# Will this change to a Trainium2 kernel pass its check?

The kernel runs 3 model parts in a row (mamba780, stable3, mt5d) on the 8 cores of one Trainium2 chip. It is written with Tile and Bass and kept as a source tree under src/, which a build step joins into one file. The check builds it, runs it in the instruction-level simulator with the race detector on, and compares the outputs with a reference. The source before the change passes.

## The change

~~~diff
--- a/src/schedule.py
+++ b/src/schedule.py
@@ -24,15 +24,16 @@
     with g.section("mamba in"):
         at.x = g.stream.vectors("m_x", nc.scalar, [(m.x, m.x[:], ins["mamba780_x"][:, :])])
         at.early = g.stream.vectors("m_early", nc.scalar, m_load.early(m, ins))
-        at.rows = g.stream.vectors("rows", nc.scalar, g.vectors.loads)
         at.pid = nc.sync.partition_id()
-        at.late = g.stream.vectors("m_late", nc.sync, m_load.late(m, ins, at.pid))
         at.w_pair = g.stream.vectors("m_pair", nc.sync, m_load.pair(m, ins))
         m_load.gate(g, m, ins, at)
+        at.late = g.stream.vectors("m_late", nc.sync, m_load.late(m, ins, at.pid))
+        at.rows = g.stream.vectors("rows", nc.sync, g.vectors.loads)
         m_load.weights(g, m, ins, at, at.pid)
         s_load.cache(g, s.k, ins["stable3_k_past"], range(1))
         g.stream.vectors("s_vectors", nc.sync, s_load.vectors(s, ins))
         s_load.cache(g, s.k, ins["stable3_k_past"], range(1, 12))
+        s_load.projections(g, s, ins)
         switch(g, LOG_EXP)
         at.ready = consts.build(g)
         at.cleared = links.clear(g, m)
@@ -56,47 +57,39 @@
         switch(g, LOG_EXP)
     x.deal(m.every[:].bitcast(INT32), m.mine[:].bitcast(INT32), "R p S c -> S p R c")
     with g.section("turn a"):
-        s_load.head_weights(g, s, ins, at.pid)
-        s_load.rest_weights(g, s, ins, at.pid)
-        t_load.heads(g, ins, at.pid, ("w_q", "w_k", "w_v"), (t.wq, t.wk, t.wv))
-        turns.turn("ADADADADADADAD")
+        turns.turn("ADADADADADADADAD")
     with g.section("mamba out"):
         finish.finish(g, m, at)
     x.gather(m.y0[:], m.y[:], "R p c -> S p R c")
     nc.gpsimd.dma_start(out=by_core(outs[0][:, :]), in_=m.y0[:])
     with g.section("turn b"):
-        turns.turn("ADADADA")
+        turns.turn("ADADADADADADAD")
 def stable(g, m, s, t, at, x, ins, outs, turns):
     nc = g.nc
     with g.section("attention"):
         own = s_load.residual(g, s, m.y0, nc.gpsimd.partition_id())
         s_norm.stats(g, s, at, m.y0)
-        nc.sync.wait_ge(g.dve.sem, at.arrived)
-        weights = s_load.projections(g, s, ins)
-        turns.turn("DA")
         s_norm.norm(g, s, at, m.y0)
-        turns.turn("ADA")
-        project.project(g, s, at, range(0, 1), weights)
-        turns.turn("DA")
-        project.project(g, s, at, range(1, 2), weights)
-        turns.turn("DA")
-        project.project(g, s, at, range(2, 5), weights)
+        project.project(g, s, at)
         v_loads = s_load.cache(g, s.v, ins["stable3_v_past"], range(8))
         nc.sync.wait_ge(*own)
         nc.sync.wait_ge(g.pe.sem, at.h_read)
         v_loads += s_load.cache(g, s.v, ins["stable3_v_past"], range(8, 12))
+        s_load.head_weights(g, s, ins, at.pid)
+        t_load.heads(g, ins, at.pid, ("w_q", "w_k", "w_v"), (t.wq, t.wk, t.wv))
+        s_load.rest_weights(g, s, ins, at.pid)
         values.clear(g, s, at)
         project.turn(g, s, at, 0)
         queries.queries(g, s, at)
-        scores.scores(g, s, at, turns, 0)
+        scores.scores(g, s, at, 0)
         scored = [at.scored]
         project.turn(g, s, at, 1)
         project.product(g, s, at)
         softmax.new_scores(g, s, at)
         scores.rows(g, s, at, 0, scored[0])
-        scores.scores(g, s, at, turns, 1)
+        scores.scores(g, s, at, 1)
         scored.append(at.scored)
-        scores.scores(g, s, at, turns, 2)
+        scores.scores(g, s, at, 2)
         softmax.powers(g, s, at, 0)
         scores.rows(g, s, at, 1, scored[1])
         softmax.weights(g, s, at, 0)
--- a/src/stable3/keys.py
+++ b/src/stable3/keys.py
@@ -3,20 +3,16 @@
 from src.stable3 import config as c
 class Keys:
     def __init__(self, g, p):
-        self.g, self.p, self.count, self.free, self.turned, self.open = g, p, 0, [None, None], {}, None
-        self.tickets = {}
+        self.g, self.p, self.count, self.free, self.open = g, p, 0, [None, None], None
     def turn(self, engines, warm_bank=None):
         g = self.g
         nc, pe, act, dve = g.nc, g.pe, g.act, g.dve
         if self.open is not g.open:
-            self.open, self.free, self.turned = g.open, [None, None], {}
+            self.open, self.free = g.open, [None, None]
         start = self.count // c.TURNS
         for letter in engines:
             tile, at = self.p.k[self.count // c.TURNS], self.count % c.TURNS
             flat = tile[:, 1024 * at:1024 * at + 1024]
-            for load in {0: (2 * (self.count // c.TURNS),), 2: (2 * (self.count // c.TURNS) + 1,)}.get(at, ()):
-                if load in self.tickets:
-                    nc.tensor.wait_ge(*self.tickets[load])
             side = self.count % 2
             ps = g.arena.bank(6 + side, BF16)
             if self.free[side]:
@@ -28,7 +24,7 @@
                 warm(g, warm_bank, 2)
             count, engine, copy = (act, nc.scalar, nc.scalar.copy) if letter == "A" else (dve, nc.vector, nc.vector.tensor_copy)
             engine.wait_ge(pe.sem, done)
-            self.free[side] = self.turned[letter] = count.sem, count.up(copy(flat, ps))
+            self.free[side] = count.sem, count.up(copy(flat, ps))
             self.count += 1
         g.finished(g.consts.ident, g.arena.pairs[3], *self.p.k[start:-(-self.count // c.TURNS)])
 
--- a/src/stable3/load.py
+++ b/src/stable3/load.py
@@ -9,13 +9,10 @@
             loads.append((p.turn, p.turn[:, i, c.ROT * s:c.ROT * (s + 1)], get(name)[0:1, :].to_broadcast([c.B, c.ROT])))
     return loads
 def projections(g, p, ins):
-    tickets = []
     for i, tile in enumerate(p.w):
-        tickets.append([])
         for j, name in enumerate(("w_q", "w_k", "w_v")):
             rows = ins["stable3_" + name].rearrange("(p k) c -> p k c", k=c.KT)[:, c.GROUP * i:c.GROUP * (i + 1), :]
-            tickets[i].append(g.stream.load(tile, tile[:, j], rows))
-    return tickets
+            g.stream.load(tile, tile[:, j], rows)
 def cache(g, tiles, source, loads=range(2 * c.PAIRS // c.IN_TILE)):
     tickets = []
     for first in (c.IN_LOAD * i for i in loads):
--- a/src/stable3/project.py
+++ b/src/stable3/project.py
@@ -1,21 +1,17 @@
 from concourse import mybir
 from src.stable3 import config as c
 Act, Alu, Axis = mybir.ActivationFunctionType, mybir.AluOpType, mybir.AxisListType
-def project(g, p, at, groups, tickets):
+def project(g, p, at):
     nc, pe, act, dve = g.nc, g.pe, g.act, g.dve
-    if 0 in groups:
-        nc.tensor.wait_ge(dve.sem, at.ht_dve)
-        nc.tensor.wait_ge(act.sem, at.ht_act)
-    for kt in range(c.GROUP * groups.start, c.GROUP * groups.stop):
-        if kt % c.GROUP == 0:
-            for ticket in tickets[kt // c.GROUP]:
-                nc.tensor.wait_ge(*ticket)
+    nc.tensor.wait_ge(dve.sem, at.ht_dve)
+    nc.tensor.wait_ge(act.sem, at.ht_act)
+    for kt in range(c.KT):
         tile = p.w[kt // c.GROUP]
         for i in range(3):
             last = nc.tensor.matmul(g.arena.bank(2 + i)[:c.B, :c.OWN], p.ht[:, kt, :], tile[:, i, kt % c.GROUP, :],
                                     start=kt == 0, stop=kt == c.KT - 1)
     at.qkv = pe.up(last)
-    g.finished(p.ht, *p.w[groups.start:groups.stop], *g.arena.pairs[1:3])
+    g.finished(p.ht, *p.w, *g.arena.pairs[1:3])
 def turn(g, p, at, i):
     nc, pe, act, dve = g.nc, g.pe, g.act, g.dve
     ps = g.arena.bank(2 + i)[:c.B, :c.OWN].rearrange("p (h e) -> p h e", h=c.HEADS)
--- a/src/stable3/scores.py
+++ b/src/stable3/scores.py
@@ -1,8 +1,8 @@
 from src.stable3 import config as c
-def scores(g, p, at, keys, n):
+def scores(g, p, at, n):
     nc, pe, dve = g.nc, g.pe, g.dve
     banks = g.arena.pairs[n % 2]
-    for ready in [*at.qb.values(), *keys.turned.values()]:
+    for ready in at.qb.values():
         nc.tensor.wait_ge(*ready)
     if n == 1:
         nc.tensor.wait_ge(dve.sem, at.turned)
~~~

## Review

The diff moves loads between queues and sections in src/schedule.py, and drops waits in keys.py and scores.py. What is the whole order of sections, loads and key turns in src/schedule.py around the changed hunks?

~~~text
$ cat -n src/schedule.py | sed -n '1,80p'
1	from types import SimpleNamespace
2	from concourse import mybir
3	import concourse.bass as bass
4	from src.common import consts
5	from src.common.clock import warm
6	from src.common.tables import EXP_TANH, LOG_EXP, switch
7	from src.mamba780 import conv, decay, finish, gate, links, mix
8	from src.mamba780 import load as m_load
9	from src.mamba780 import norm as m_norm
10	from src.mt5d import add_out, cross_attention, forward, own_attention, prepare, source
11	from src.mt5d import load as t_load
12	from src.mt5d import norm as t_norm
13	from src.stable3 import config as sc
14	from src.stable3 import keys, masks, out, project, queries, scores, softmax, values
15	from src.stable3 import load as s_load
16	from src.stable3 import norm as s_norm
17	Engine = mybir.EngineType
18	ORDERED = {Engine.PE, Engine.Activation, Engine.DVE, Engine.Pool}
19	INT32 = mybir.dt.int32
20	def by_core(columns):
21	    return columns.rearrange("t (r c) -> t r c", r=8)
22	def mamba(g, m, s, t, at, x, ins, outs, turns):
23	    nc = g.nc
24	    with g.section("mamba in"):
25	        at.x = g.stream.vectors("m_x", nc.scalar, [(m.x, m.x[:], ins["mamba780_x"][:, :])])
26	        at.early = g.stream.vectors("m_early", nc.scalar, m_load.early(m, ins))
27	        at.rows = g.stream.vectors("rows", nc.scalar, g.vectors.loads)
28	        at.pid = nc.sync.partition_id()
29	        at.late = g.stream.vectors("m_late", nc.sync, m_load.late(m, ins, at.pid))
30	        at.w_pair = g.stream.vectors("m_pair", nc.sync, m_load.pair(m, ins))
31	        m_load.gate(g, m, ins, at)
32	        m_load.weights(g, m, ins, at, at.pid)
33	        s_load.cache(g, s.k, ins["stable3_k_past"], range(1))
34	        g.stream.vectors("s_vectors", nc.sync, s_load.vectors(s, ins))
35	        s_load.cache(g, s.k, ins["stable3_k_past"], range(1, 12))
36	        switch(g, LOG_EXP)
37	        at.ready = consts.build(g)
38	        at.cleared = links.clear(g, m)
39	        queries.clear(g, s)
40	        masks.masks(g, s, at)
41	        conv.diagonals(g, m, at, range(3, 5), at.early, 7)
42	        m_norm.norm(g, m, at)
43	        decay.steps(g, m, at)
44	        switch(g, EXP_TANH)
45	        conv.diagonals(g, m, at, range(0, 3), at.late, 6)
46	        at.pair = conv.conv(g, m, at, m.w_pair, at.w_pair, (3, 2), (4, 5))
47	        decay.fade(g, m, at)
48	        at.vectors = g.vectors.turn(g, at.rows, 7)
49	        gate.gate(g, m, at)
50	        links.links(g, m, at)
51	        conv.skips(g, m, at)
52	        at.val = conv.conv(g, m, at, m.w_val, at.w_val, (0, 3), (6, 7))
53	        links.weighted(g, m, at)
54	        mix.mix(g, m, at)
55	        mix.parts(g, m, at)
56	        switch(g, LOG_EXP)
57	    x.deal(m.every[:].bitcast(INT32), m.mine[:].bitcast(INT32), "R p S c -> S p R c")
58	    with g.section("turn a"):
59	        s_load.head_weights(g, s, ins, at.pid)
60	        s_load.rest_weights(g, s, ins, at.pid)
61	        t_load.heads(g, ins, at.pid, ("w_q", "w_k", "w_v"), (t.wq, t.wk, t.wv))
62	        turns.turn("ADADADADADADAD")
63	    with g.section("mamba out"):
64	        finish.finish(g, m, at)
65	    x.gather(m.y0[:], m.y[:], "R p c -> S p R c")
66	    nc.gpsimd.dma_start(out=by_core(outs[0][:, :]), in_=m.y0[:])
67	    with g.section("turn b"):
68	        turns.turn("ADADADA")
69	def stable(g, m, s, t, at, x, ins, outs, turns):
70	    nc = g.nc
71	    with g.section("attention"):
72	        own = s_load.residual(g, s, m.y0, nc.gpsimd.partition_id())
73	        s_norm.stats(g, s, at, m.y0)
74	        nc.sync.wait_ge(g.dve.sem, at.arrived)
75	        weights = s_load.projections(g, s, ins)
76	        turns.turn("DA")
77	        s_norm.norm(g, s, at, m.y0)
78	        turns.turn("ADA")
79	        project.project(g, s, at, range(0, 1), weights)
80	        turns.turn("DA")
~~~

That read showed the order of sections and loads through line 80; the old tree issues projections inside "attention" after a wait on at.arrived, the new one inside "mamba in". The diff uses g.section, g.finished and g.open; what does src/common/section.py wait for when a section opens and closes?

~~~text
$ cat -n src/common/section.py | sed -n '1,60p'
1	class Count:
2	    def __init__(self, tc, name):
3	        self.sem, self.n = tc.alloc_semaphore(name), 0
4	    def up(self, instruction):
5	        instruction.then_inc(self.sem, 1)
6	        self.n += 1
7	        return self.n
8	class Program:
9	    def __init__(self, tc, arena, consts, vectors, stream):
10	        self.tc, self.nc, self.arena, self.consts, self.vectors, self.stream = tc, tc.nc, arena, consts, vectors, stream
11	        self.pe, self.act, self.dve, self.pool = (Count(tc, n) for n in ("pe", "act", "dve", "pool"))
12	        self.open = None
13	    def section(self, name):
14	        return Section(self, name)
15	    def finished(self, *tensors):
16	        for count in (self.pe, self.act, self.dve, self.pool):
17	            if count.n:
18	                self.open.done.setdefault((count.sem, count.n), []).extend(t[:] for t in tensors)
19	class Section:
20	    def __init__(self, program, name):
21	        self.program, self.done = program, {}
22	        self.guard = program.tc.tile_critical(name=name, done=self.done)
23	    def __enter__(self):
24	        p = self.program
25	        for count in (p.pe, p.act, p.dve, p.pool):
26	            count.n = 0
27	        p.open = self
28	        p.stream.enter(self.done)
29	        self.guard.__enter__()
30	        return self
31	    def __exit__(self, *error):
32	        self.program.open = None
33	        return self.guard.__exit__(*error)
~~~

Each section resets the four engine counts, calls p.stream.enter with its done map, and enters tile_critical; finished adds tensors to that map. How does the stream behind g.stream.load and g.stream.vectors pick queues, count tickets and record which tiles a load fills?

~~~text
$ cat -n src/common/stream.py | sed -n '1,60p'
1	DEPTH = 8
2	class Stream:
3	    def __init__(self, tc):
4	        self.tc, self.nc = tc, tc.nc
5	        self.ring = [tc.alloc_semaphore(f"load{i}") for i in range(DEPTH)]
6	        self.counts, self.issued, self.done = [0] * DEPTH, 0, None
7	        self.flight = DEPTH
8	    def enter(self, done):
9	        self.counts, self.done = [0] * DEPTH, done
10	    def load(self, tensor, out, source):
11	        slot = self.issued % DEPTH
12	        sem = self.ring[slot]
13	        if self.counts[slot]:
14	            self.nc.sync.wait_ge(sem, self.counts[slot])
15	        before = (self.issued - self.flight) % DEPTH
16	        if self.flight < DEPTH and self.counts[before]:
17	            self.nc.sync.wait_ge(self.ring[before], self.counts[before])
18	        self.nc.sync.dma_start(out=out, in_=source).then_inc(sem, 16)
19	        self.issued += 1
20	        self.counts[slot] += 16
21	        self.done[(sem, self.counts[slot])] = [tensor[:]]
22	        return sem, self.counts[slot]
23	    def vectors(self, name, engine, loads, *sources):
24	        sem, count = self.tc.alloc_semaphore(name), 16 * len(loads)
25	        for _, out, source in loads:
26	            engine.dma_start(out=out, in_=source).then_inc(sem, 16)
27	        self.done[(sem, count)] = [t[:] for t in {id(t): t for t in [*sources, *(t for t, _, _ in loads)]}.values()]
28	        return sem, count
~~~

Stream.load puts its DMA on nc.sync; the done map names the filled tile. The diff's s_load.projections fills p.w, passed as s; where does the plan of stable3 place w and k, and what shares their bytes?

~~~text
$ cat -n src/stable3/plan.py | sed -n '1,60p'
1	from src.common.arena import BF16, F32
2	from src.stable3 import config as c
3	class Plan:
4	    def __init__(self, r):
5	        def take(region, name, shape, dtype):
6	            tensor = region.take("s_" + name, shape, dtype)
7	            setattr(self, name, tensor)
8	        keys, values, first, second, third = (x.again() for x in (r.keys, r.values, r.first, r.second, r.third))
9	        self.k = [keys.take(f"s_k{i}", [128, c.IN_TILE * c.ROW], BF16) for i in range(c.PAIRS // c.IN_TILE)]
10	        self.v = [values.take(f"s_v{i}", [128, c.IN_TILE * c.ROW], BF16) for i in range(c.PAIRS // c.IN_TILE)]
11	        self.w = [third.take(f"s_w{i}", [128, 3, c.GROUP, c.OWN], BF16) for i in range(c.KT // c.GROUP)]
12	        take(first, "wo_head", [c.HEAD, 32, c.HEAD_OUT], BF16)
13	        take(first, "wo_rest", [c.HEAD, 32, c.REST_OUT], BF16)
14	        take(r.values.again(49920), "h", [128, c.D], BF16)
15	        take(second, "every", [c.HEAD, 32 * c.B + 32], BF16)
16	        for name, shape, dtype in (
17	            ("gb", [128, 2, c.KT], BF16), ("gain", [128, 2, c.KT], F32), ("turn", [c.B, 2, 2 * c.ROT], BF16),
18	            ("sums", [128, 3], F32), ("weights", [128, 3], F32), ("mean", [128, 1], F32), ("sq", [128, 2], F32), ("var", [128, 1], F32),
19	            ("log", [128, 1], F32), ("rstd", [128, 1], F32),
20	            ("ht", [128, c.KT, c.B], BF16), ("q", [c.B, c.HEADS, 2 * c.PAD + c.HEAD], BF16), ("k_new", [c.B, c.HEADS, c.HEAD], BF16), ("straight", [c.B, 2, c.HEADS, 2 * c.ROT], F32), ("swap", [c.B, 2, c.HEADS, 2, c.ROT], F32),
21	            ("v_new", [c.B, c.OWN], BF16), ("s_new", [c.B, c.HEADS], F32),
22	            ("new", [128, c.THIRDS], F32), ("top", [128, c.THIRDS], F32), ("shift_by", [128, c.THIRDS], F32), ("total", [128, c.THIRDS], F32),
23	            ("p_new", [128, c.THIRDS], F32), ("inverse", [128, c.THIRDS], F32),
24	            ("by_seq", [c.B, 2, 16], F32),
25	            ("third", [c.B, c.THIRDS], F32),
26	            ("by_pair", [128, 16, 2], F32),
27	            ("by_head", [128, 2, 2], F32),
28	            ("by_side", [128, 2], F32),
29	            ("x_head", [c.B, c.HEAD_OUT], BF16), ("x_rest", [c.B, c.REST_OUT], BF16),
30	        ):
31	            take(r.rest, name, shape, dtype)
32	        work = r.third.again()
33	        for name, shape, dtype in (
34	            ("product", [c.B, c.HEADS, c.HEAD], F32), ("s_spread", [c.B, 2, 2, 16, 2], F32), ("qb", [128, 12, c.HEADS, c.B], BF16),
35	            ("mask", [128, c.LOW, 2, 16], F32), ("st", [128, c.THIRDS, c.SPAN], F32), ("e", [128, c.THIRDS, c.SPAN], BF16), ("p", [128, c.THIRDS, c.SPAN], BF16),
36	            ("pb", [128, c.THIRDS, c.LOW, c.IN_THIRD, 2 * c.HEADS], BF16), ("p_spread", [128, c.THIRDS, 32], F32),
37	            ("new_diag", [c.B, c.HEADS, c.B], BF16), ("mix", [c.HEAD, c.HEADS, c.B], BF16),
38	            ("y_head", [c.B, c.HEAD_OUT], BF16), ("y_rest", [c.B, c.REST_OUT], BF16),
39	        ):
40	            take(work, name, shape, dtype)
41	        self.spare = work
42	        self.gaps = [second, first, r.rest]
~~~

The tiles w0 on start in a view of r.third, wo_head and wo_rest in r.first, and the work list with product, qb and mask also begins on r.third.again(). Open hazards: w loaded early over live mamba or mask bytes, lost ticket waits in project.py, lost turned waits in scores.py. The diff's mamba code uses m; what does src/mamba780/plan.py put in third, first and second?

~~~text
$ cat -n src/mamba780/plan.py | sed -n '1,60p'
1	from src.common.arena import BF16, F32
2	from src.mamba780 import config as c
3	class Plan:
4	    def __init__(self, r):
5	        self.tensors = []
6	        work = r.values.again()
7	        def take(region, name, shape, dtype):
8	            tensor = region.take("m_" + name, shape, dtype, self.tensors)
9	            setattr(self, name, tensor)
10	        first, second = r.first.again(), r.second.again()
11	        take(first, "w_pair", [128, c.KT, 256], BF16)
12	        take(first, "w_val", [128, c.KT, c.OWN], BF16)
13	        take(first, "w_z", [128, c.KT, c.OWN], BF16)
14	        take(second, "w_o", [128, c.TILES, c.D], BF16)
15	        for name, shape, dtype in (
16	            ("x", [128, c.D], BF16), ("x_own", [128, c.OUT], BF16), ("w_dt", [128, c.KT, c.HEADS], BF16),
17	            ("g_a", [128, c.KT], BF16), ("skip", [128, c.HEADS], BF16),
18	            ("dt_bias", [128, c.HEADS], BF16), ("a_log", [128, c.HEADS], BF16), ("taps", [c.TAPS, 5 * 128], BF16),
19	            ("xt", [128, c.KT, 128], BF16), ("junk", [128, c.D], BF16), ("ssq", [128, 1], F32), ("rstd", [128, 1], F32),
20	            ("log", [128, 1], F32), ("rdiag", [128, 128], F32), ("rb", [128, 128], F32),
21	            ("z", [128, c.HEADS], F32), ("z_abs", [128, c.HEADS], F32), ("z_exp", [128, c.HEADS], F32), ("z_log", [128, c.HEADS], F32),
22	            ("dt", [128, c.HEADS], F32), ("ea", [128, c.HEADS], F32), ("adt", [128, c.HEADS], F32),
23	            ("adt_up", [128, c.HEADS, 128], F32), ("fade", [128, c.HEADS, 128], BF16),
24	            ("taps_t", [128, 5 * c.TAPS], F32), ("tap_diag", [128, 5, c.TAPS, 128], BF16), ("skip_diag", [128, c.TILES, 128], BF16),
25	            ("wide", [128, 5, 3 + 128], BF16), ("tanh", [128, 5, 128], F32), ("ut", [128, 5, 128], BF16),
26	            ("gm", [128, 128], BF16), ("link", [128, c.HEADS, 128], BF16), ("vd", [128, c.HEADS, 128], BF16),
27	            ("gate", [128, c.TILES, 128], F32), ("gate_tanh", [128, c.TILES, 128], F32), ("sg", [128, c.TILES, 128], F32),
28	            ("sgo", [128, c.TILES, 128], F32), ("m", [128, c.TILES, 128], BF16), ("mg", [128, c.TILES, 128], BF16),
29	            ("m2", [128, c.TILES, 128], BF16), ("mine", [128, 8, c.PART], BF16),
30	            ("sq", [128, 1], F32), ("sq_log", [128, 1], F32), ("r2", [128, 1], F32), ("y", [128, c.OUT], BF16),
31	        ):
32	            take(work, name, shape, dtype)
33	        inbox = r.values.again(55040)
34	        take(inbox, "every", [128, 8, c.PART], BF16)
35	        take(inbox, "y0", [128, 8, c.OUT], BF16)
~~~

The mamba plan takes w_pair, w_val, w_z in first, w_o in second, and its work list, every and y0 in values; it takes nothing in third. Both plans take tiles from regions of an r; where are those regions' offsets and sizes set, and who else takes from third or keys?

~~~text
$ grep -rnE '\b(third|keys|values|first|second|rest)\b *[,=].*Region|r\.(third|keys|values|first|second|rest)\b|class (Region|Arena|Regions)|\.again\(|def (again|take)|\.spare|\.gaps|flight|_overlap|tickets|p\.w\b|s\.w\b|\.arrived|\.turned|scores\.scores|keys\.Keys|ht_act|ht_dve' src
src/main.py:28:        t = DecoderPlan(arena, s.spare, s.gaps)
src/stable3/norm.py:10:    sums = at.arrived = dve.up(nc.vector.tensor_reduce(p.sums[:], x.rearrange("p (i c) -> p i c", i=3), Axis.X, Alu.add))
src/stable3/norm.py:41:                at.ht_act = act.up(nc.scalar.activation(p.ht[:, kt, :], src, Act.Identity, scale=gain, bias=bias))
src/stable3/norm.py:43:                at.ht_dve = dve.up(nc.vector.tensor_scalar(p.ht[:, kt, :], src, gain, bias, Alu.mult, Alu.add))
src/stable3/queries.py:11:    nc.tensor.wait_ge(dve.sem, at.turned)
src/stable3/values.py:23:def values(g, p, at, tickets, n):
src/stable3/values.py:30:            nc.tensor.wait_ge(*tickets[pair // c.IN_LOAD])
src/stable3/project.py:4:def project(g, p, at, groups, tickets):
src/stable3/project.py:7:        nc.tensor.wait_ge(dve.sem, at.ht_dve)
src/stable3/project.py:8:        nc.tensor.wait_ge(act.sem, at.ht_act)
src/stable3/project.py:11:            for ticket in tickets[kt // c.GROUP]:
src/stable3/project.py:13:        tile = p.w[kt // c.GROUP]
src/stable3/project.py:18:    g.finished(p.ht, *p.w[groups.start:groups.stop], *g.arena.pairs[1:3])
src/stable3/project.py:32:    at.turned = dve.up(nc.vector.tensor_tensor(out[:, :, :2 * c.ROT], p.straight[:, i], p.swap[:, i].rearrange("p h s r -> p h (s r)"), Alu.add))
src/stable3/project.py:38:    nc.vector.wait_ge(dve.sem, at.turned)
src/stable3/plan.py:5:        def take(region, name, shape, dtype):
src/stable3/plan.py:8:        keys, values, first, second, third = (x.again() for x in (r.keys, r.values, r.first, r.second, r.third))
src/stable3/plan.py:14:        take(r.values.again(49920), "h", [128, c.D], BF16)
src/stable3/plan.py:31:            take(r.rest, name, shape, dtype)
src/stable3/plan.py:32:        work = r.third.again()
src/stable3/plan.py:41:        self.spare = work
src/stable3/plan.py:42:        self.gaps = [second, first, r.rest]
src/stable3/scores.py:5:    for ready in [*at.qb.values(), *keys.turned.values()]:
src/stable3/scores.py:8:        nc.tensor.wait_ge(dve.sem, at.turned)
src/stable3/load.py:12:    tickets = []
src/stable3/load.py:13:    for i, tile in enumerate(p.w):
src/stable3/load.py:14:        tickets.append([])
src/stable3/load.py:17:            tickets[i].append(g.stream.load(tile, tile[:, j], rows))
src/stable3/load.py:18:    return tickets
src/stable3/load.py:20:    tickets = []
src/stable3/load.py:24:        tickets.append(g.stream.load(tiles[first // c.IN_TILE], tile[:, at:at + c.IN_LOAD, :], rows))
src/stable3/load.py:25:    return tickets
src/stable3/keys.py:6:        self.g, self.p, self.count, self.free, self.turned, self.open = g, p, 0, [None, None], {}, None
src/stable3/keys.py:7:        self.tickets = {}
src/stable3/keys.py:12:            self.open, self.free, self.turned = g.open, [None, None], {}
src/stable3/keys.py:18:                if load in self.tickets:
src/stable3/keys.py:19:                    nc.tensor.wait_ge(*self.tickets[load])
src/stable3/keys.py:31:            self.free[side] = self.turned[letter] = count.sem, count.up(copy(flat, ps))
src/mamba780/plan.py:6:        work = r.values.again()
src/mamba780/plan.py:7:        def take(region, name, shape, dtype):
(63 lines in all)
~~~

The listing, cut at 40 of 63 lines, showed main.py:28 passing s.spare and s.gaps to a later plan, but not the regions' offsets. src/main.py and the import of src.common.arena follow from there; how does src/common size and place third, values and first, and does take or again check bounds?

~~~text
$ grep -rnE . src/common/arena.py
1:from concourse import mybir
2:from src.common import memory
3:BF16, F32 = mybir.dt.bfloat16, mybir.dt.float32
4:BYTES = {BF16: 2, F32: 4}
5:class Region:
6:    def __init__(self, arena, start, end):
7:        self.arena, self.start, self.end, self.at = arena, start, end, start
8:    def again(self, skip=0):
9:        return Region(self.arena, self.start + skip, self.end)
10:    def take(self, name, shape, dtype, owner=None):
11:        count = BYTES[dtype]
12:        for n in shape[1:]:
13:            count *= n
14:        at = (self.at + 31) // 32 * 32
15:        assert at + count <= self.end, f"{name}: {at + count - self.end} bytes too many"
16:        self.at = at + count
17:        tensor = self.arena.nc.alloc_sbuf_tensor_at(name, list(shape), dtype, offset=self.arena.base + at)
18:        if owner is not None:
19:            owner.append(tensor)
20:        return tensor
21:class Arena:
22:    def __init__(self, nc, stack):
23:        self.nc = nc
24:        slab = stack.enter_context(nc.sbuf_tensor("arena", [128, memory.SIZE], mybir.dt.uint8))
25:        self.base = nc.lookup_mloc(slab).addr
26:        for name, (start, end) in memory.SPANS.items():
27:            setattr(self, name, Region(self, start, end))
28:        self.pairs = [nc.alloc_psum_tensor(f"pair{i}", [128, 1024], F32) for i in range(4)]
29:    def bank(self, i, dtype=F32):
30:        span = self.pairs[i // 2][:, 512 * (i % 2):512 * (i % 2) + 512]
31:        return span if dtype is F32 else span.bitcast(dtype)
~~~

take asserts only the end of the region, places tiles at raw offsets in one arena, and again restarts a view at the region's start plus a skip. The spans come from memory.SPANS; do the spans of third, values, first, second and keys overlap in src/common/memory.py?

~~~text
$ grep -rnE . src/common/memory.py
1:SIZE = 211968
2:SPANS = {
3:    "keys": (0, 61440),
4:    "values": (61440, 122976),
5:    "first": (122976, 147552),
6:    "second": (147552, 156864),
7:    "third": (156864, 195264),
8:    "rest": (195264, 211968),
9:}
~~~

The six spans are disjoint: third is bytes 156864 to 195264, 38400 bytes, and mamba tiles sit in values, first and second. Third's other tenants remain open: masks.masks, queries.clear, consts.build and g.vectors run in "mamba in" beside the early w loads. Where are the group sizes, vectors and consts placed, and which tiles do those functions write?

~~~text
$ grep -rnE 'arena\.(third|rest|keys|first|second|values)\b|^(B|D|KT|GROUP|OWN|HEADS|HEAD|PAIRS|IN_TILE|IN_LOAD|ROW|TURNS|LOW|THIRDS|SPAN)\b.*=|Vectors\(|Consts\(|DecoderPlan\(|p\.(mask|qb|s_spread|p_spread|product|pb|new_diag|st)\b.*(mem|fill|iota|affine|copy)|(memset|iota|affine_select)\(' src
src/main.py:26:        g = Program(tc, arena, Consts(arena.rest), Vectors(arena.rest), Stream(tc))
src/main.py:28:        t = DecoderPlan(arena, s.spare, s.gaps)
src/stable3/queries.py:5:    g.pool.up(g.nc.gpsimd.memset(p.q[:], 0.0))
src/stable3/masks.py:16:    pool.up(nc.gpsimd.memset(p.weights[:, :2], -2.0 / c.D))
src/stable3/masks.py:17:    pool.up(nc.gpsimd.memset(p.weights[:, 2:], -1.0 / c.D))
src/stable3/config.py:1:B = 96
src/stable3/config.py:2:PAIRS = B // 2
src/stable3/config.py:3:D = 2560
src/stable3/config.py:5:KT = D // 128
src/stable3/config.py:6:GROUP = 4
src/stable3/config.py:7:HEADS = 4
src/stable3/config.py:8:HEAD = 80
src/stable3/config.py:10:LOW = 8
src/stable3/config.py:11:ROW = HEAD * LOW
src/stable3/config.py:12:OWN = HEADS * HEAD
src/stable3/config.py:17:THIRDS, IN_THIRD = 3, 16
src/stable3/config.py:18:SPAN = 32 * LOW
src/stable3/config.py:21:IN_TILE = 8
src/stable3/config.py:22:IN_LOAD = 4
src/stable3/config.py:23:TURNS = IN_TILE * ROW // 1024
src/stable3/values.py:7:    at.pb_zero = pool.up(nc.gpsimd.memset(p.pb[:], 0.0))
src/stable3/values.py:8:    pool.up(nc.gpsimd.memset(p.every[:, 32 * c.B:], 0.0))
src/mamba780/config.py:1:D = 1536
src/mamba780/config.py:2:KT = D // 128
src/mamba780/config.py:3:OWN = 3072 // 8
src/mamba780/config.py:6:HEADS = 6
src/mamba780/links.py:7:    pool.up(nc.gpsimd.memset(p.wide[:, :, 0:3], 0.0))
src/mamba780/links.py:8:    cleared = pool.up(nc.gpsimd.memset(p.vd[:], 0.0))
src/common/consts.py:20:        pool.up(nc.gpsimd.memset(tensor[:], value))
src/common/consts.py:24:        filled = ready[name] = pool.up(nc.gpsimd.memset(out, 1.0))
src/common/consts.py:27:            ready[name] = pool.up(nc.gpsimd.affine_select(out, out, [[sign, 128]], compare, 0.0, base=0, channel_multiplier=-sign))
src/mt5d/config.py:2:D = 768
src/mt5d/config.py:3:KT = D // 128
src/mt5d/config.py:8:OWN = 96
src/mt5d/prepare.py:7:        pool.up(nc.gpsimd.memset(tensor[:], 0.0))
src/mt5d/prepare.py:8:    cleared = pool.up(nc.gpsimd.memset(p.hide[:], 0.0))
src/mt5d/prepare.py:11:        pool.up(nc.gpsimd.affine_select(p.hide[:, i, :], p.hide[:, i, :], [[-1, c.T]], Alu.is_ge, c.HIDE, base=0, channel_multiplier=1))
~~~

config.py gives w as five tiles of 3*4*320*2 = 7680 bytes, which fill third's 38400 exactly; Consts and Vectors lie in rest; qb, mask and pb share bytes with w. A further hazard is wo_head, wo_rest and t.wq now loaded inside "attention" with no kept ticket. Does src/schedule.py, read so far to line 80, use out in that section or a later one?

~~~text
$ cat -n src/schedule.py | sed -n '80,159p'
80	        turns.turn("DA")
81	        project.project(g, s, at, range(1, 2), weights)
82	        turns.turn("DA")
83	        project.project(g, s, at, range(2, 5), weights)
84	        v_loads = s_load.cache(g, s.v, ins["stable3_v_past"], range(8))
85	        nc.sync.wait_ge(*own)
86	        nc.sync.wait_ge(g.pe.sem, at.h_read)
87	        v_loads += s_load.cache(g, s.v, ins["stable3_v_past"], range(8, 12))
88	        values.clear(g, s, at)
89	        project.turn(g, s, at, 0)
90	        queries.queries(g, s, at)
91	        scores.scores(g, s, at, turns, 0)
92	        scored = [at.scored]
93	        project.turn(g, s, at, 1)
94	        project.product(g, s, at)
95	        softmax.new_scores(g, s, at)
96	        scores.rows(g, s, at, 0, scored[0])
97	        scores.scores(g, s, at, turns, 1)
98	        scored.append(at.scored)
99	        scores.scores(g, s, at, turns, 2)
100	        softmax.powers(g, s, at, 0)
101	        scores.rows(g, s, at, 1, scored[1])
102	        softmax.weights(g, s, at, 0)
103	        softmax.powers(g, s, at, 1)
104	        scores.rows(g, s, at, 2, at.scored)
105	        softmax.weights(g, s, at, 1)
106	        softmax.powers(g, s, at, 2)
107	        softmax.weights(g, s, at, 2)
108	        nc.sync.wait_ge(g.pe.sem, at.scored)
109	        t_load.rows(g, ins, "mem", t.mem)
110	        t_load.heads(g, ins, at.pid, ("w_ck", "w_cv", "w_cq"), (t.wck, t.wcv, t.wcq))
111	        for n in range(sc.THIRDS):
112	            values.values(g, s, at, v_loads, n)
113	        values.new_weights(g, s, at)
114	        values.finish(g, s, at)
115	    x.gather(s.every[:, :32 * sc.B].rearrange("p (r h b) -> p r h b", r=8, h=sc.HEADS), s.mix[:], "R p h b -> S p R h b")
116	    src = source.Source(g, t)
117	    with g.section("source"):
118	        prepare.prepare(g, t)
119	        src.turn("ADADAD")
120	    with g.section("head out"):
121	        span = slice(0, sc.HEAD_OUT)
122	        out.add(g, s.y_head, s.x_head, 2, span, out.multiply(g, s, s.wo_head, 2, span))
123	    x.gather(t.x[:], s.y_head[:], "R p c -> S p R c")
124	    with g.section("source keys"):
125	        src.keys(0)
126	        src.keys(1)
127	    return src
128	def decoder(g, s, t, at, x, ins, outs, src):
129	    nc = g.nc
130	    every1, every2 = (e[:].rearrange("p (r t) -> p r t", r=8) for e in (t.every1, t.every2))
131	    with g.section("own attention"):
132	        t_norm.norm(g, t, at, t.x, 0)
133	        nc.sync.wait_ge(g.pe.sem, g.pe.n)
134	        t_load.out_weights(g, ins, "w_o", t.wo)
135	        own_attention.projections(g, t, at)
136	        own_attention.scores(g, t, at)
137	        src.values()
138	        own_attention.mix(g, t, at)
139	    x.gather(every1, t.mix[:], "R p t -> S p R t")
140	    with g.section("clock a"):
141	        warm(g, 7, 13)
142	    mid, tail = slice(0, sc.MID_OUT), slice(sc.MID_OUT, sc.REST_OUT)
143	    with g.section("cross attention"):
144	        halves = add_out.add_out(g, t, at, t.every1, t.wo, t.x, t.x1)
145	        nc.sync.wait_ge(g.pe.sem, at.added)
146	        t_load.out_weights(g, ins, "w_co", t.wco)
147	        for name, tile in (("w_gate", t.wg), ("w_up", t.wu), ("w_down", t.wd)):
148	            t_load.rows(g, ins, name, tile)
149	        t_norm.norm(g, t, at, t.x1, 1, halves)
150	        q = t_norm.project(g, t, at, t.wcq, 3)
151	        t_norm.spread(g, t, at)
152	        t_norm.queries(g, t, at, q, 3)
153	        cross_attention.scores(g, t, at)
154	        done = out.multiply(g, s, s.wo_rest, 2, mid)
155	        cross_attention.softmax(g, t, at)
156	        cross_attention.mix(g, t, at)
157	        out.add(g, s.y_rest, s.x_rest, 2, mid, done)
158	    x.gather(every2, t.cmix[:], "R p t -> S p R t")
159	    with g.section("cross out"):
~~~

The listing names s.wo_head in "head out" (line 122) and s.wo_rest in "cross attention" (line 154), both after "attention"; inside "attention" it names no use of these two or of t.wq, t.wk and t.wv. The diff moves at.late behind m_load.gate on nc.sync; do gate, late, pair or weights in src/mamba780 wait on an engine, on at.late, or share a semaphore?

~~~text
$ cat -n src/mamba780/load.py | sed -n '1,60p'
1	import concourse.bass as bass
2	from src.mamba780 import config as c
3	def get(ins, name):
4	    return ins["mamba780_" + name]
5	def spread(vector):
6	    return vector.unsqueeze(0).to_broadcast([128, vector.shape[0]])
7	def early(p, ins):
8	    return [
9	        (p.taps, p.taps[:, c.OWN:], get(ins, "taps")[:, c.INNER:]),
10	        (p.g_a, p.g_a[:], get(ins, "g_a").rearrange("(p k) -> p k", k=c.KT)),
11	        (p.w_dt, p.w_dt[:], get(ins, "w_dt").rearrange("(p k) h -> p k h", k=c.KT)),
12	        (p.dt_bias, p.dt_bias[:], spread(get(ins, "dt_bias")[:])),
13	        (p.a_log, p.a_log[:], spread(get(ins, "a_log")[:])),
14	    ]
15	def pair(p, ins):
16	    return [(p.w_pair, p.w_pair[:], get(ins, "w_u").rearrange("(p k) c -> p k c", k=c.KT)[:, :, c.INNER:])]
17	def late(p, ins, pid):
18	    return [
19	        (p.taps, p.taps[:, :c.OWN], get(ins, "taps")[:, bass.ds(pid * c.OWN, c.OWN)]),
20	        (p.skip, p.skip[:], spread(get(ins, "skip")[:])),
21	        (p.x_own, p.x_own[:], get(ins, "x")[:, bass.ds(pid * c.OUT, c.OUT)]),
22	    ]
23	def gate(g, p, ins, at):
24	    at.w_z = g.stream.load(p.w_z, p.w_z[:], ins["mamba780_w_z"].rearrange("(p k) c -> p k c", k=c.KT))
25	def weights(g, p, ins, at, pid):
26	    u = ins["mamba780_w_u"].rearrange("(p k) c -> p k c", k=c.KT)
27	    at.w_val = g.stream.load(p.w_val, p.w_val[:], u[:, :, bass.ds(pid * c.OWN, c.OWN)])
28	    at.w_o = g.stream.load(p.w_o, p.w_o[:], ins["mamba780_w_o"].rearrange("(j p) c -> p j c", p=128))
~~~

Gate, late, pair and weights are plain DMAs with no wait on an engine or on at.late, so moving late blocks nothing there. The largest open risk is w filling third during "mamba in" while masks.masks runs, with mask in third. Does any line write or read the third tiles mask, qb, product, st, e, p or pb, and where?

~~~text
$ grep -rnE '(\bp|\bs)\.(mask|qb|product|s_spread|st|e|p|pb|p_spread|new_diag|y_head|y_rest)\b|^def (masks|clear)|pe\.sem, at\.(qkv|h_read)|at\.h_read =' src/stable3
src/stable3/norm.py:36:        at.h_read = pe.up(turned)
src/stable3/norm.py:37:        (nc.scalar if bank == 1 else nc.vector).wait_ge(pe.sem, at.h_read)
src/stable3/queries.py:4:def clear(g, p):
src/stable3/queries.py:24:        free[bank] = at.qb[letter] = count.sem, count.up(copy(p.qb[:, 2 * i:2 * i + 2].rearrange("p i h b -> p (i h b)"), ps))
src/stable3/queries.py:25:    g.finished(p.q, p.qb, k.ident, g.arena.pairs[0], g.arena.pairs[2])
src/stable3/masks.py:4:def masks(g, p, at):
src/stable3/values.py:4:def clear(g, p, at):
src/stable3/values.py:6:    nc.gpsimd.wait_ge(pe.sem, at.qkv)
src/stable3/values.py:7:    at.pb_zero = pool.up(nc.gpsimd.memset(p.pb[:], 0.0))
src/stable3/values.py:9:    g.finished(p.pb, p.every)
src/stable3/values.py:15:    spread = dve.up(nc.vector.tensor_tensor(p.p_spread[:], pairs, p.p_new[:].unsqueeze(2).to_broadcast(shape), Alu.mult))
src/stable3/values.py:18:    done = pe.up(nc.tensor.matmul(ps, p.p_spread[:].rearrange("p n i -> p (n i)"), p.by_head[:].rearrange("p a l -> p (a l)"), start=True, stop=True))
src/stable3/values.py:21:    at.new_diag = dve.up(nc.vector.tensor_tensor(p.new_diag[:], k.ident32[:c.B, :c.B].unsqueeze(1).to_broadcast(shape), ps.unsqueeze(2).to_broadcast(shape), Alu.mult))
src/stable3/values.py:22:    g.finished(p.p_spread, p.by_pair, p.p_new, p.by_head, p.new_diag, k.ident32, g.arena.pairs[3])
src/stable3/values.py:35:            last = nc.tensor.matmul(mix[:cols, 2 * pair:2 * pair + 2, :], tile[:, first:first + cols], p.pb[:, n, s, i, :],
src/stable3/values.py:38:    g.finished(p.pb, *p.v[2 * n:2 * n + 2], g.arena.pairs[2])
src/stable3/values.py:44:        last = nc.tensor.matmul(mix[:, h, :], p.v_new[:, c.HEAD * h:c.HEAD * h + c.HEAD], p.new_diag[:, h, :], start=False, stop=h == 3, skip_group_check=True)
src/stable3/values.py:48:    g.finished(p.v_new, p.new_diag, p.mix, g.arena.pairs[2])
src/stable3/project.py:23:    nc.vector.wait_ge(pe.sem, at.qkv)
src/stable3/project.py:36:    nc.scalar.wait_ge(pe.sem, at.qkv)
src/stable3/project.py:39:    both = dve.up(nc.vector.tensor_tensor(p.product[:], p.q[:, :, c.PAD:c.PAD + c.HEAD], p.k_new[:], Alu.mult))
src/stable3/project.py:41:    summed = dve.up(nc.vector.tensor_reduce(p.s_new[:], p.product[:], Axis.X, Alu.add))
src/stable3/project.py:46:        at.s_spread = dve.up(nc.vector.tensor_tensor(p.s_spread[:, q], p.by_seq[:, q].unsqueeze(1).unsqueeze(3).to_broadcast(shape), new, Alu.mult))
src/stable3/project.py:47:    g.finished(p.v_new, p.q, p.k_new, p.product, p.s_new, p.s_spread, p.by_seq, g.arena.pairs[2])
src/stable3/scores.py:16:            last = nc.tensor.matmul(banks[:, col:col + 8 * count], tile[:, chunk:chunk + 128], p.qb[:, done:done + count, :, 2 * pair:2 * pair + 2],
src/stable3/scores.py:20:    g.finished(p.qb, *p.k[2 * n:2 * n + 2], banks)
src/stable3/scores.py:28:        at.st[n] = dve.up(nc.vector.transpose(p.st[quad, n, :], src))
src/stable3/scores.py:29:    g.finished(p.st, banks)
src/stable3/softmax.py:6:    at.mask = dve.up(nc.vector.tensor_scalar(p.mask[:], p.by_side[:].unsqueeze(1).unsqueeze(3).to_broadcast([128, c.LOW, 2, 16]), -c.HIDE, c.HIDE, Alu.mult, Alu.add))
src/stable3/softmax.py:9:    done = pe.up(nc.tensor.matmul(ps, p.s_spread[:].rearrange("p q a i l -> p (q a i l)"), p.third[:], start=True, stop=True))
src/stable3/softmax.py:12:    g.finished(p.s_spread, p.third, p.new, p.by_side, p.mask, g.arena.pairs[3])
src/stable3/softmax.py:18:    top = dve.up(nc.vector.tensor_tensor_reduce(p.st[:, n, :], p.st[:, n, :], p.mask[:].rearrange("p s l i -> p (s l i)"), 1.0, p.new[:, one],
src/stable3/softmax.py:23:    act.up(nc.scalar.activation(p.e[:, n, :], p.st[:, n, :], Act.Exp, bias=p.shift_by[:, one], scale=c.SCALE, accum_out=p.total[:, one]))
src/stable3/softmax.py:25:    g.finished(p.top, p.st, p.mask, p.shift_by, p.e, p.total, p.p_new, p.new)
src/stable3/softmax.py:34:    scaled = dve.up(nc.vector.tensor_scalar(p.p[:, n, :], p.e[:, n, :], p.inverse[:, one], None, Alu.mult))
src/stable3/softmax.py:40:        at.pb[n] = dve.up(nc.vector.transpose(p.pb[quad, n, :, :, 2 * quarter:2 * quarter + 2], p.p[quad, n, :].rearrange("p (s x) -> p s x", s=c.LOW)))
src/stable3/softmax.py:41:    g.finished(p.e, p.total, p.p_new, p.inverse, p.p, p.pb)
~~~

That listing shows no third tile touched in masks.py, so w is not struck from there; qb, pb, product and mask are written in attention code, with waits on at.qkv at project.py:23, 36 and values.py:6. Left unread: tile_critical's own source, the t plan and the reads in x.gather. Does the check on the changed kernel agree with passes?

## Verdict

1. The change loads w in "mamba in", delays wo_head, wo_rest and the t heads to "attention", finishes the key turns before it, reorders small loads, and drops the waits on arrived, tickets and turned.
2. Early w: memory.py gives disjoint spans. Five w tiles of 7680 bytes fill third's 38400. The mamba plan takes nothing there; Consts and Vectors lie in rest; the grep shows no third tile in masks.py. Closed for those tenants.
3. Reuse after project: values.py:6 (gpsimd) and project.py:23 (vector) wait for at.qkv before pb and product are written; queries.py:11 waits for at.turned before qb. Closed.
4. Tickets: stream.py:21 records each w load in the done map of "mamba in", so the entry of "attention" likely waits for it.
5. Turned keys: 16 plus 14 turns equal six tiles of five; keys.py's finished call names k tiles 0 to 3, then 3 to 5. Scores now rely on the section boundary.
6. Late weights: the listing names wo_head in "head out" and wo_rest in "cross attention", later sections.
7. Queue order: ring waits need only earlier DMAs.
8. Heaviest risk: v loads lose the arrived wait on sync, while v shares values with m.y, which the gather reads. Tile likely orders this. tile_critical and the t plan were not read, so this remains open but weighs less than passing.

Forecast: passes.

## The check

~~~text
tile_stack_mamba780_stable3_mt5d.py: 43 modules, 1520 lines
Relative error of output 0 in the simulator: 3.768e-03
Relative error of output 1 in the simulator: 4.822e-03
Relative error of output 2 in the simulator: 7.800e-03
1 passed
~~~

## What the pass rests on

The changed kernel passed, and the trace left tile_critical unread; the lost ticket waits on w now likely rest on the done map written at src/common/stream.py:21. Where in lib/concourse is tile_critical defined, and where does it handle its done argument?

~~~text
$ grep -rnE 'def tile_critical|tile_critical\(|\bdone\b' lib/concourse
(library or docs, not printed)
~~~

The listing pointed to lib/concourse/tile_rust.pyi, with tile_critical at line 849 and its done argument at line 854. What do the lines there say about what a tensor missing from done, or one with a smaller count, makes later sections wait for?

~~~text
$ cat -n lib/concourse/tile_rust.pyi | sed -n '845,920p'
(library or docs, not printed)
~~~

Of tile_critical those lines give only the signature, and they say nothing of a tensor missing from done. Do the pages in docs/ name done= and say what an uncovered access in a critical section makes later readers wait for?

~~~text
$ grep -rnE 'done=|done\b.*critical|critical.*\bdone\b|tile_critical' docs
(library or docs, not printed)
~~~

The listing pointed to docs/trainium-docs/programming-models/02-tile.md, lines 118 to 160, where tiles listed under done= count as finished when their keys are reached and left-out tensors get a separate rule. What does that section say of an entry that names a tile under too early a value, and which waits happen at a later section's entry?

~~~text
$ cat -n docs/trainium-docs/programming-models/02-tile.md | sed -n '116,170p'
(library or docs, not printed)
~~~

By line 147, a tile named by more than one key counts as done once every one of those values is reached; by line 153, with done=, Tile makes code after the section wait for a listed tile's value where that code relies on what the body did with the tile. Listed values have to be true (line 168), and mistakes here that Tile does not catch race or hang (line 166). The guard on w is thus likely the key of each load. Does docs say whether the race detector goes by ordering or by overlap in time?

~~~text
$ grep -rnE '[Rr]ace detector|RaceCondition|detect_race|happens.before|vector clock' docs
(library or docs, not printed)
~~~

For the detector, ordering likely counts rather than overlap in time. The done entry of each w load is the guard left after project.py lost its tickets. Does the kernel fail when the second and third load of each w tile name no tile?

Stream.load at src/common/stream.py:21 lists each w tile under the ticket of each of its three loads, and by lines 147 and 153 of 02-tile.md the matmuls of project, which depend on those loads, wait for those values; project has no ticket waits of its own. The patch keeps the keys but lists the tile under the ticket of w_q alone. The w_k and w_v loads then stay in the counts while nothing makes PE wait for the last of them, which no later ring wait inside "mamba in" covers. PE's matmuls should race with those DMA writes.

~~~diff
--- a/src/stable3/load.py
+++ b/src/stable3/load.py
@@ -12,7 +12,9 @@
     for i, tile in enumerate(p.w):
         for j, name in enumerate(("w_q", "w_k", "w_v")):
             rows = ins["stable3_" + name].rearrange("(p k) c -> p k c", k=c.KT)[:, c.GROUP * i:c.GROUP * (i + 1), :]
-            g.stream.load(tile, tile[:, j], rows)
+            ticket = g.stream.load(tile, tile[:, j], rows)
+            if j:
+                g.stream.done[ticket] = []
 def cache(g, tiles, source, loads=range(2 * c.PAIRS // c.IN_TILE)):
     tickets = []
     for first in (c.IN_LOAD * i for i in loads):
~~~

The build succeeds and the simulator's race detector stops the run with a RaceCondition between a DMA write to one of the later s_w tiles and a PE matmul of project in "attention".

~~~text
tile_stack_mamba780_stable3_mt5d.py: 43 modules, 1522 lines
E   concourse.bass_interp.WorkerRaceCondition: Worker process crashed during simulation: 1 (exit code 1), 2 (exit code 1), 3 (exit code 1), 4 (exit code 1), 5 (exit code 1), 6 (exit code 1), 7 (exit code 1), 8 (exit code 1)
E   Worker 1 raised bass_rust.RaceCondition: Single-core race (core 0)
E   READ(timed_kernel/s_w0_167) without proper synchronization with prior op WRITE(timed_kernel/s_w0_167) that updates load0 to 48, but this READ only waited on load0 >= 32. The prior op is SDMA packets on HWDGE queue of SP (qSPDynamicHW) engines 0,1,2,3,4,5,6,7,8,9,10,11,12,13,14,15 (#30 on engine 0).
E   Prior Instruction I-328 :  SP DMACopy wait:S[load0]>=32 out=[dt.bfloat16@timed_kernel/s_w0_167_set+1280:[[3840, 128], [1, 1280]]] in=[dt.bfloat16@stable3_w_k_set:[[6400, 128], [1, 1280]]] queue=qSPDynamicHW mode=Copy oob_is_err=True cce_op=AluOpType.bypass single_packet=False ant_dge_precooked=True  update:S[load0]+=16 layer=timed_kernel
E   Current Instruction I-1219 :  PE Matmult out=[dt.float32@pair1_set+512:[[1024, 96], [1, 320]]] in=[dt.bfloat16@timed_kernel/s_w0_167_set+1280:[[3840, 128], [1, 320]], dt.bfloat16@timed_kernel/s_ht_186_set:[[1920, 128], [1, 96]]] start_tensor_calc=True stop_tensor_calc=False tile_size=(128, 128) tile_position=(0, 0)  layer=timed_kernel
E   Prior WRITE AP: PhysicalAccessPattern(ap=[[3840, 128], [1, 1280]], offset=1280, dtype=dt.bfloat16, dynamic_ap_info=None, memref='timed_kernel/s_w0_167', memsetref='timed_kernel/s_w0_167_set', shape_register=None, bass_ap=None)
E   Current READ AP: PhysicalAccessPattern(ap=[[3840, 128], [1, 320]], offset=1280, dtype=dt.bfloat16, dynamic_ap_info=None, memref='timed_kernel/s_w0_167', memsetref='timed_kernel/s_w0_167_set', shape_register=None, bass_ap=None)
E   Shadow view of prior WRITE:595
E   Shadow view of current READ:916
E   Prior Instruction Traceback:
E     File "test_sim_stack_mamba780_stable3_mt5d.py", line 1161, in test_tile_stack_mamba780_stable3_mt5d
E       _rtest()
E     File "test_sim_stack_mamba780_stable3_mt5d.py", line 867, in test_tile_stack_mamba780_stable3_mt5d
E       _ret = tile_stack_mamba780_stable3_mt5d_kernel(tc, ins, outs)
E     File "src/main.py:33, in tile_stack_mamba780_stable3_mt5d_kernel
E       schedule__run(g, m, s, t, common_exchange__Exchange(cc), ins, outs)
E     File "src/schedule.py:178, in schedule__run
E       schedule__mamba(g, m, s, t, at, x, ins, outs, turns)
E     File "src/schedule.py:36, in schedule__mamba
E       stable3_load__projections(g, s, ins)
E     File "src/stable3/load.py:15, in stable3_load__projections
E       ticket = g.stream.load(tile, tile[:, j], rows)
E     File "src/common/stream.py:18, in load
E       self.nc.sync.dma_start(out=out, in_=source).then_inc(sem, 16)
E   Current Instruction Traceback:
E     File "test_sim_stack_mamba780_stable3_mt5d.py", line 1161, in test_tile_stack_mamba780_stable3_mt5d
E       _rtest()
E     File "test_sim_stack_mamba780_stable3_mt5d.py", line 867, in test_tile_stack_mamba780_stable3_mt5d
E       _ret = tile_stack_mamba780_stable3_mt5d_kernel(tc, ins, outs)
E     File "src/main.py:33, in tile_stack_mamba780_stable3_mt5d_kernel
E       schedule__run(g, m, s, t, common_exchange__Exchange(cc), ins, outs)
E     File "src/schedule.py:179, in schedule__run
E       src = schedule__stable(g, m, s, t, at, x, ins, outs, turns)
E     File "src/schedule.py:73, in schedule__stable
E       stable3_project__project(g, s, at)
E     File "src/stable3/project.py:11, in stable3_project__project
E       last = nc.tensor.matmul(g.arena.bank(2 + i)[:stable3_config__B, :stable3_config__OWN], p.ht[:, kt, :], tile[:, i, kt % stable3_config__GROUP, :],
E   caused by RuntimeError: in instruction I-1219: OpDebugInfo(OpDebugInfoData { op_name: None, tensorizer_id: None, filename: Some("tile_stack_mamba780_stable3_mt5d.py"), lineno: Some(1001), bass_funcname: Some("stable3_project__project"), kernel_name: Some("test_tile_stack_mamba780_stable3_mt5d:timed_kernel"), 
E   (The other workers' errors are in this exception's `raised`, and on stderr.)
1 failed
~~~

## Why

The changed project.py takes no tickets, yet the kernel passes: Stream.load lists each w tile in the done map of "mamba in" under the values of its three loads. By 02-tile.md, with done=, Tile makes code after the section that relies on what its body did with a listed tile wait for that tile's values, all of them if several. The try left the w_k and w_v values without a tile. PE's matmul then read s_w0 having waited only for load0 >= 32, while the w_k load raises load0 to 48: RaceCondition. The runs do not isolate the other dropped waits.

The try's forecast named a later s_w tile, but the report names s_w0; the ring wait at stream.py:14 is on nc.sync, not PE.

In these versions, project held where each of a w tile's three loads had a ticket wait or a done entry naming the tile, and failed where two had neither.

Read before the verdict: src/schedule.py:1-80, src/common/section.py:1-60, src/common/stream.py:1-60, src/stable3/plan.py:1-60, src/mamba780/plan.py:1-60, src/schedule.py:80-159, src/mamba780/load.py:1-60.
